# Will this change to a Trainium2 kernel pass its check?

The kernel runs 3 model parts in a row (granite350, mixerl, yuan) on the 8 cores of one Trainium2 chip. It is written with Tile and Bass and kept as a source tree under src/, which a build step joins into one file. The check builds it, runs it in the instruction-level simulator with the race detector on, and compares the outputs with a reference. The source before the change passes.

## The change

~~~diff
--- a/src/granite350/front.py
+++ b/src/granite350/front.py
@@ -55,7 +55,7 @@
     for h in range(2):
         S.pe.wait(S.dve, flipped[h])
         done = accumulate(S, nc, ar.bank(2)[:, 0:256], [(m.hT[:, i, :], w[:, i, :]) for i in range(4 * h, 4 * h + 4)], first=h == 0, last=h == 1)
-    warm.keep(S, nc, k, 5, 14)
+    warm.keep(S, nc, k, 5, 22)
     S.dve.wait(S.pe, done)
     S.dve.wait(S.pool, r1)
     a, b = m.rope_a[:, 0:256], m.rope_b[:, 0:256]
--- a/src/granite350/mlp.py
+++ b/src/granite350/mlp.py
@@ -103,7 +103,7 @@
 def output(S, nc, k, e):
     m, own = k.g, rows(e, True)
     k.y0_ready = []
-    for n, (line, eng) in enumerate(((S.dve, nc.vector), (S.pool, nc.gpsimd))):
+    for n, (line, eng) in enumerate(((S.dve, nc.vector), ((S.pool, nc.gpsimd), (S.dve, nc.vector))[e])):
         half = slice(512 * n, 512 * n + 512)
         k.y0_ready.append((line, line.settle(eng.tensor_tensor(m.y0[own, half], m.got[own, half], m.x1[own, half], op=ALU.add))))
         S.leave(line, m.y0, m.got, m.x1)
--- a/src/granite350/order.py
+++ b/src/granite350/order.py
@@ -19,7 +19,8 @@
         query.run(S, nc, k)
     for out, src in ((g.kall, g.kr), (g.vall, g.v)):
         ex.send(out[:], src[:], **rows_to_all)
-    k.stream.batch("w_o1", gains[1], rows, *own, "w_down1", sent=(g.kr, g.v))
+    k.stream.batch("w_q1", sent=(g.kr,))
+    k.stream.batch("w_o1", gains[1], rows, *own, "w_down1", sent=(g.v,))
     with k.beats.section("granite_own") as S:
         attention.run(S, nc, k)
         mixout.run(S, nc, k)
--- a/src/mixerl/channels.py
+++ b/src/mixerl/channels.py
@@ -3,29 +3,30 @@
 from src.common.types import ACT, BF, F32
 from src.mixerl import config as C
 from src.yuan import fold as yuan_fold
-NORM_BANKS = (4, 5, 4)
+NORM_BANKS = (6, 7, 6)
 def factors(S, nc, k):
     m, c = k.m, k.consts
     for j in range(C.TILES):
         last = nc.vector.bn_aggr(m.small[:, 16 * j : 16 * j + 2], m.x2full[:, :, 384 + 12 * j : 396 + 12 * j].bitcast(F32))
     came = S.dve.mark(last)
     S.pe.wait(S.dve, came)
-    warm.keep(S, nc, k, 7, 12)
+    warm.keep(S, nc, k, 5, 12)
     S.pool.wait(S.dve, came)
     var = m.small[:, 0 : 16 * C.TILES].rearrange("p (j s) -> p j s", s=16)[:, :, 1]
     S.dve.wait(S.pool, norms.rsqrt(S, nc, var, var, 1.0, C.EPS, c.half[:].broadcast_to((128, C.TILES))))
-def norm(S, nc, k, tiles):
-    m, c, ar = k.m, k.consts, k.arena
-    for j in tiles:
-        src = m.x2full[:, :, 128 * j : 128 * j + 128]
-        h = S.dve.mark(norms.apply(nc, m.hj[j][:].rearrange("p (c f) -> p c f", c=8), src, m.small[:, 16 * j : 16 * j + 2]))
-        S.pe.wait(S.dve, h)
-        out = ar.bank(NORM_BANKS[j]).bitcast(BF)
-        cols = m.hj[j][:].rearrange("p (q i) -> p i q", i=8)
-        t = transpose.blocks(S, nc, c.ident, [out[:, 128 * i : 128 * i + 128] for i in range(8)], [cols[:, i, :] for i in range(8)])
-        line, copy = ((S.act, nc.scalar.copy), (S.dve, nc.vector.tensor_copy))[j > 0]
-        line.wait(S.pe, t)
-        k.hT_ready[j] = (line, line.mark(copy(m.hT[:, :, 128 * j : 128 * j + 128], out.rearrange("p (i t) -> p i t", i=8))))
+def apply(S, nc, k, j):
+    m = k.m
+    src = m.x2full[:, :, 128 * j : 128 * j + 128]
+    return S.dve.mark(norms.apply(nc, m.hj[j][:].rearrange("p (c f) -> p c f", c=8), src, m.small[:, 16 * j : 16 * j + 2]))
+def turn(S, nc, k, j, normed):
+    m, c = k.m, k.consts
+    S.pe.wait(S.dve, normed)
+    out = k.arena.bank(NORM_BANKS[j]).bitcast(BF)
+    cols = m.hj[j][:].rearrange("p (q i) -> p i q", i=8)
+    t = transpose.blocks(S, nc, c.ident, [out[:, 128 * i : 128 * i + 128] for i in range(8)], [cols[:, i, :] for i in range(8)])
+    line, copy = ((S.act, nc.scalar.copy), (S.dve, nc.vector.tensor_copy))[j > 0]
+    line.wait(S.pe, t)
+    k.hT_ready[j] = (line, line.mark(copy(m.hT[:, :, 128 * j : 128 * j + 128], out.rearrange("p (i t) -> p i t", i=8))))
 def up(S, nc, k, group):
     m, ar = k.m, k.arena
     w = k.stream.tiles["m_up"]
@@ -57,24 +58,26 @@
     k.hT_ready = {}
     scaled = yuan_fold.scale(S, nc, k, 3)
     factors(S, nc, k)
-    norm(S, nc, k, C.FIRST)
+    for j in C.FIRST:
+        turn(S, nc, k, j, apply(S, nc, k, j))
+    normed = apply(S, nc, k, 2)
     S.dve.wait(S.act, scaled)
     yuan_fold.add(S, nc, k, 3)
     up(S, nc, k, C.FIRST)
+    turn(S, nc, k, 2, normed)
     for j in C.FIRST:
         down(S, nc, k, j)
     k.gelu_done = []
-    S.leave(S.pe, m.hT, c.ident, c.zeros, k.stream.tiles["m_up"], *ar.pairs[0:2], *m.hj[0:2])
+    S.leave(S.pe, m.hT, c.ident, c.zeros, k.stream.tiles["m_up"], *ar.pairs[0:2], *m.hj)
     S.leave(S.act, m.hT, m.gc, m.b_up, *ar.pairs[0:2])
-    S.leave(S.dve, m.x2full, m.hT, m.small, *ar.pairs[0:2], *m.hj[0:2])
+    S.leave(S.dve, m.x2full, m.hT, m.small, *ar.pairs[0:2], *m.hj)
     S.leave(S.pool, m.small, c.half)
 def last(S, nc, k):
-    m, c, ar = k.m, k.consts, k.arena
-    norm(S, nc, k, C.LAST)
+    m, ar = k.m, k.arena
+    k.hT_ready = {j: (S.act, 0) for j in C.LAST}
     up(S, nc, k, C.LAST)
     k.gelu_done = []
     nc.scalar.preload_act_table(ACT.Silu)
-    S.leave(S.pe, m.hT, m.gc, c.ident, k.stream.tiles["m_up"], *ar.pairs[0:3], m.hj[2])
+    S.leave(S.pe, m.hT, m.gc, k.stream.tiles["m_up"], *ar.pairs[0:2])
     S.leave(S.act, m.gc, m.b_up, *ar.pairs[0:2])
-    S.leave(S.dve, m.x2full, m.hT, m.small, m.hj[2], ar.pairs[2])
 
--- a/src/mixerl/order.py
+++ b/src/mixerl/order.py
@@ -25,8 +25,10 @@
     with section("granite_late_down") as S:
         mlp.late_down(S, nc, k)
     yuan_fold.section(k, 2, 3)
+    with section("yuan_pad") as S:
+        yuan_hidden.pad_weights(S, nc, k)
     ex.pair(g.got[mlp.rows(mlp.LATE, True), :], g.part[mlp.rows(mlp.LATE, False), :])
-    warm.waiting(k, 6, 12)
+    warm.waiting(k, 5, 12)
     k.stream.batch("y_in6", sent=(m.x2b,))
     with section("mixer_channels") as S:
         channels.first(S, nc, k)
@@ -35,19 +37,17 @@
     k.stream.batch("y_in7", sent=m.part[0:2])
     with section("mixer_last") as S:
         channels.last(S, nc, k)
-    yuan_fold.section(k, 4, 5)
-    warm.waiting(k, 7, 8)
+    with section("granite_late_output") as S:
+        mlp.output(S, nc, k, mlp.LATE)
     with section("mixer_output") as S:
         output.first(S, nc, k)
     ex.gather_rows(m.y1[0], m.y1o[0])
-    with section("yuan_pad") as S:
-        yuan_hidden.pad_weights(S, nc, k)
     k.stream.batch("y_down2", sent=m.y1o[0:1])
     with section("mixer_down2") as S:
         channels.down(S, nc, k, 2)
     ex.scatter(m.got[2], m.part[2])
-    yuan_fold.section(k, 5, 8)
-    with section("granite_late_output") as S:
-        mlp.output(S, nc, k, mlp.LATE)
-    warm.waiting(k, 7, 20)
+    with section("yuan_fold7") as S:
+        yuan_fold.on_pool(S, nc, k, 7)
+    yuan_fold.section(k, 4, 7)
+    warm.waiting(k, 7, 16)
 
--- a/src/yuan/fold.py
+++ b/src/yuan/fold.py
@@ -15,6 +15,12 @@
     w, first, second = _halves(k, i)
     S.dve.mark(nc.vector.scalar_tensor_tensor(first, first, k.g_y[:, i : i + 1], second, op0=ALU.mult, op1=ALU.add))
     S.leave(S.dve, w, k.consts.cols)
+def on_pool(S, nc, k, i):
+    w, first, second = _halves(k, i)
+    S.pool.settle(nc.gpsimd.tensor_scalar(second, second, k.g_y[:, 8 + i : 9 + i], None, op0=ALU.mult))
+    S.pool.settle(nc.gpsimd.tensor_scalar(first, first, k.g_y[:, i : i + 1], None, op0=ALU.mult))
+    S.pool.mark(nc.gpsimd.tensor_tensor(first, first, second, op=ALU.add))
+    S.leave(S.pool, w, k.consts.cols)
 def section(k, a, b, scaled=False):
     with k.beats.section(f"yuan_fold{a}") as S:
         for i in range(a, b):
--- a/src/yuan/plan.py
+++ b/src/yuan/plan.py
@@ -37,5 +37,5 @@
         for q in range(2):
             a, n = C.HID[2 * i + q]
             parts.append((w["w_down"][a : a + n, :], lambda t, q=q, n=n: t[0:n, q, :]))
-        stream.add(f"y_down{i}", [128, 2, C.DIM], parts, slot=(11, 12, 10)[i])
+        stream.add(f"y_down{i}", [128, 2, C.DIM], parts, slot=(11, 10, 12)[i])
 
~~~

## Review

The diff moves the third norm of src/mixerl/channels.py into first, puts the transposes into banks 6, 7, 6 and gives last a placeholder hT_ready of (S.act, 0). Starting from that hunk: which banks, waits and marks do factors, norm, up, down and last use before the change?

~~~text
$ cat -n src/mixerl/channels.py | sed -n '1,80p'
1	from src.common import norms, transpose, warm
2	from src.common.matmul import accumulate
3	from src.common.types import ACT, BF, F32
4	from src.mixerl import config as C
5	from src.yuan import fold as yuan_fold
6	NORM_BANKS = (4, 5, 4)
7	def factors(S, nc, k):
8	    m, c = k.m, k.consts
9	    for j in range(C.TILES):
10	        last = nc.vector.bn_aggr(m.small[:, 16 * j : 16 * j + 2], m.x2full[:, :, 384 + 12 * j : 396 + 12 * j].bitcast(F32))
11	    came = S.dve.mark(last)
12	    S.pe.wait(S.dve, came)
13	    warm.keep(S, nc, k, 7, 12)
14	    S.pool.wait(S.dve, came)
15	    var = m.small[:, 0 : 16 * C.TILES].rearrange("p (j s) -> p j s", s=16)[:, :, 1]
16	    S.dve.wait(S.pool, norms.rsqrt(S, nc, var, var, 1.0, C.EPS, c.half[:].broadcast_to((128, C.TILES))))
17	def norm(S, nc, k, tiles):
18	    m, c, ar = k.m, k.consts, k.arena
19	    for j in tiles:
20	        src = m.x2full[:, :, 128 * j : 128 * j + 128]
21	        h = S.dve.mark(norms.apply(nc, m.hj[j][:].rearrange("p (c f) -> p c f", c=8), src, m.small[:, 16 * j : 16 * j + 2]))
22	        S.pe.wait(S.dve, h)
23	        out = ar.bank(NORM_BANKS[j]).bitcast(BF)
24	        cols = m.hj[j][:].rearrange("p (q i) -> p i q", i=8)
25	        t = transpose.blocks(S, nc, c.ident, [out[:, 128 * i : 128 * i + 128] for i in range(8)], [cols[:, i, :] for i in range(8)])
26	        line, copy = ((S.act, nc.scalar.copy), (S.dve, nc.vector.tensor_copy))[j > 0]
27	        line.wait(S.pe, t)
28	        k.hT_ready[j] = (line, line.mark(copy(m.hT[:, :, 128 * j : 128 * j + 128], out.rearrange("p (i t) -> p i t", i=8))))
29	def up(S, nc, k, group):
30	    m, ar = k.m, k.arena
31	    w = k.stream.tiles["m_up"]
32	    for j in group:
33	        S.pe.wait(*k.hT_ready[j])
34	    cols = slice(128 * group[0], 128 * group[-1] + 128)
35	    k.gelu_done = []
36	    for n in range(4):
37	        out = ar.bank(n)[:, 0 : 128 * len(group)]
38	        t = accumulate(S, nc, out, [(w[:, i, 128 * n : 128 * n + 128], m.hT[:, i, cols]) for i in range(8)])
39	        S.act.wait(S.pe, t)
40	        k.gelu_done.append(S.act.mark(nc.scalar.activation(m.gc[:, n, cols], out, ACT.Gelu_apprx_tanh, bias=m.b_up[:, n : n + 1])))
41	def down(S, nc, k, j):
42	    m, ar = k.m, k.arena
43	    w = k.stream.tiles["m_down"]
44	    for mark in k.gelu_done:
45	        S.pe.wait(S.act, mark)
46	    for n in range(2):
47	        out = ar.bank(4 + 2 * (j % 2) + n)
48	        t = accumulate(S, nc, out, [(m.gc[:, q, 128 * j : 128 * j + 128], w[:, q, 512 * n : 512 * n + 512]) for q in range(4)])
49	        line, copy = ((S.act, nc.scalar.copy), (S.dve, nc.vector.tensor_copy))[n]
50	        line.wait(S.pe, t)
51	        line.mark(copy(m.part[j][:, 4 * n : 4 * n + 4, :], out.rearrange("p (c f) -> p c f", c=4)))
52	    S.leave(S.pe, m.gc, w, ar.pairs[2 + j % 2])
53	    S.leave(S.act, m.part[j], ar.pairs[2 + j % 2])
54	    S.leave(S.dve, m.part[j], ar.pairs[2 + j % 2])
55	def first(S, nc, k):
56	    m, c, ar = k.m, k.consts, k.arena
57	    k.hT_ready = {}
58	    scaled = yuan_fold.scale(S, nc, k, 3)
59	    factors(S, nc, k)
60	    norm(S, nc, k, C.FIRST)
61	    S.dve.wait(S.act, scaled)
62	    yuan_fold.add(S, nc, k, 3)
63	    up(S, nc, k, C.FIRST)
64	    for j in C.FIRST:
65	        down(S, nc, k, j)
66	    k.gelu_done = []
67	    S.leave(S.pe, m.hT, c.ident, c.zeros, k.stream.tiles["m_up"], *ar.pairs[0:2], *m.hj[0:2])
68	    S.leave(S.act, m.hT, m.gc, m.b_up, *ar.pairs[0:2])
69	    S.leave(S.dve, m.x2full, m.hT, m.small, *ar.pairs[0:2], *m.hj[0:2])
70	    S.leave(S.pool, m.small, c.half)
71	def last(S, nc, k):
72	    m, c, ar = k.m, k.consts, k.arena
73	    norm(S, nc, k, C.LAST)
74	    up(S, nc, k, C.LAST)
75	    k.gelu_done = []
76	    nc.scalar.preload_act_table(ACT.Silu)
77	    S.leave(S.pe, m.hT, m.gc, c.ident, k.stream.tiles["m_up"], *ar.pairs[0:3], m.hj[2])
78	    S.leave(S.act, m.gc, m.b_up, *ar.pairs[0:2])
79	    S.leave(S.dve, m.x2full, m.hT, m.small, m.hj[2], ar.pairs[2])
~~~

Channels lines 41-54 show down(1) writing banks 6 and 7 after waits on gelu_done alone, while the new turn of tile 2 has DVE copying out of bank 6. Open hazards: that overwrite, hT between sections, the (S.act, 0) wait, the w_q1 batch, the y_down slots. What defines wait, mark, leave, settle, accumulate, keep, batch and the pairs?

~~~text
$ grep -rnE 'def (wait|mark|leave|settle|section|accumulate|keep|waiting|batch|blocks|add|bank|apply|tiles|pad_weights|output|scale|rsqrt)\b|FIRST|LAST\b|pairs =|^class ' src
src/common/transpose.py:1:def blocks(S, nc, ident, out, sources):
src/common/warm.py:1:def keep(S, nc, k, bank, count):
src/common/warm.py:9:def waiting(k, bank, count):
src/common/section.py:1:class Line:
src/common/section.py:4:    def mark(self, inst):
src/common/section.py:8:    def settle(self, inst):
src/common/section.py:11:    def wait(self, line, n):
src/common/section.py:15:class Section:
src/common/section.py:29:    def leave(self, line, *tensors):
src/common/section.py:32:class Beats:
src/common/section.py:36:    def section(self, name):
src/common/arena.py:9:class Arena:
src/common/arena.py:19:        self.pairs = [nc.alloc_psum_tensor(f"pair{i}", [128, 1024], F32) for i in range(4)]
src/common/arena.py:29:    def bank(self, i):
src/common/arena.py:31:class Region:
src/common/stream.py:4:class Stream:
src/common/stream.py:9:    def add(self, name, shape, parts, slot=None):
src/common/stream.py:11:    def batch(self, *items, sent=()):
src/common/consts.py:3:class Consts:
src/common/matmul.py:1:def accumulate(S, nc, out, pairs, first=True, last=True):
src/common/exchange.py:4:class Exchange:
src/common/norms.py:7:def rsqrt(S, nc, out, in_, scale, eps, half):
src/common/norms.py:17:def apply(nc, out, src, stats):
src/granite350/query.py:5:class State:
src/granite350/mlp.py:26:            pairs = [(x[:, 4 * h + i, :], w[:, i, 512 * n : 512 * n + 512]) for i in range(4)]
src/granite350/mlp.py:58:        pairs = [(k.g.hidT[:, 2 * e + f, i, :], w[:, i, 512 * n : 512 * n + 512]) for i in range(4)]
src/granite350/mlp.py:103:def output(S, nc, k, e):
src/build.py:43:class Module:
src/mixerl/config.py:5:FIRST, LAST = (0, 1), (2,)
src/mixerl/order.py:33:    for j in C.FIRST:
src/mixerl/channels.py:60:    norm(S, nc, k, C.FIRST)
src/mixerl/channels.py:63:    up(S, nc, k, C.FIRST)
src/mixerl/channels.py:64:    for j in C.FIRST:
src/mixerl/channels.py:73:    norm(S, nc, k, C.LAST)
src/mixerl/channels.py:74:    up(S, nc, k, C.LAST)
src/mixerl/fold.py:15:def scale(S, nc, k):
src/yuan/fold.py:9:def scale(S, nc, k, i):
src/yuan/fold.py:14:def add(S, nc, k, i):
src/yuan/fold.py:18:def section(k, a, b, scaled=False):
src/yuan/hidden.py:42:    pairs = [ar.pairs[i] for i in RING]
(41 lines in all)
~~~

The grep showed the definitions: Line and Section in src/common/section.py, FIRST (0, 1) and LAST (2,) in src/mixerl/config.py. This read follows S.wait, S.mark and S.leave of the diff: what exactly does a wait count, and what does leave do?

~~~text
$ cat -n src/common/section.py | sed -n '1,75p'
1	class Line:
2	    def __init__(self, eng, sem):
3	        self.eng, self.sem, self.n, self.met = eng, sem, 0, {}
4	    def mark(self, inst):
5	        inst.then_inc(self.sem, 1)
6	        self.n += 1
7	        return self.n
8	    def settle(self, inst):
9	        self.wait(self, self.mark(inst))
10	        return self.n
11	    def wait(self, line, n):
12	        if n > self.met.get(line, 0):
13	            self.eng.wait_ge(line.sem, n)
14	            self.met[line] = n
15	class Section:
16	    def __init__(self, tc, sems, name):
17	        self.tc, self.name, self.done = tc, name, {}
18	        nc = tc.nc
19	        self.pe, self.act, self.dve, self.pool = (Line(e, s) for e, s in zip((nc.tensor, nc.scalar, nc.vector, nc.gpsimd), sems))
20	    def __enter__(self):
21	        self.body = self.tc.tile_critical(name=self.name, done=self.done)
22	        self.body.__enter__()
23	        return self
24	    def __exit__(self, *exc):
25	        for line in (self.pe, self.act, self.dve, self.pool):
26	            if line.n:
27	                self.done.setdefault((line.sem, line.n), [])
28	        return self.body.__exit__(*exc)
29	    def leave(self, line, *tensors):
30	        if line.n:
31	            self.done.setdefault((line.sem, line.n), []).extend(t[:] for t in tensors)
32	class Beats:
33	    def __init__(self, tc):
34	        self.tc, self.k = tc, 0
35	        self.sets = [[tc.alloc_semaphore(f"{e}{i}") for e in ("pe", "act", "dve", "pool")] for i in range(2)]
36	    def section(self, name):
37	        self.k += 1
38	        return Section(self.tc, self.sets[self.k % 2], name)
~~~

Section.py lines 11-14 show a wait counts marks of one named line alone, so a wait on an ACT mark is not itself a wait on a DVE mark. Leave only fills the done map of the section. Following the accumulate call of channels.py line 48: does src/common/matmul.py add any wait of its own before the first write to a bank?

~~~text
$ cat -n src/common/matmul.py | sed -n '1,30p'
1	def accumulate(S, nc, out, pairs, first=True, last=True):
2	    n = len(pairs)
3	    for i, (lhsT, rhs) in enumerate(pairs):
4	        inst = nc.tensor.matmul(out, lhsT=lhsT, rhs=rhs, start=first and i == 0, stop=last and i == n - 1)
5	    return S.pe.mark(inst)
~~~

The section lines left open which waits turn and down inherit. From the transpose.blocks call of the diff's turn: does src/common/transpose.py make PE wait for anything before it returns the mark that the DVE copy out of bank 6 waits for?

~~~text
$ cat -n src/common/transpose.py | sed -n '1,30p'
1	def blocks(S, nc, ident, out, sources):
2	    for o, s in zip(out, sources):
3	        last = nc.tensor.transpose(o, s, ident[:])
4	    return S.pe.mark(last)
~~~

Matmul.py lines 1-5 and transpose.py lines 1-4 add no wait, so bank 6 in down(1) has no PE wait on the DVE copy. From the ar.bank calls and pairs in the diff: does bank 6 of src/common/arena.py really give the same bytes in turn and in down, half of pair 3?

~~~text
$ cat -n src/common/arena.py | sed -n '1,60p'
1	from src.common.types import F32, U8
2	SLOT, SLOTS = 8192, 13
3	RING, CONST, RECV, WORK = 0, 106496, 110592, 163328
4	END = 212832
5	CELLS = dict(
6	    x=2048, y0=2048, hT=2048, rope_a=4096, rope_b=4096, kr=512, v=512, qr=2048, vx=4160, kT=8192, qT=4096, p=4096,
7	    mixT=2048, mixN=2048, small=512, small2=512, xs=2080, xo=2080, part=2048,
8	)
9	class Arena:
10	    def __init__(self, nc, stack):
11	        self.nc = nc
12	        self.base = -(-nc.sbuf_base // 32) * 32
13	        stack.enter_context(nc.sbuf_tensor("arena", [128, END], U8))
14	        at, self.cells = WORK, {}
15	        for name, size in CELLS.items():
16	            self.cells[name] = (at, at + size)
17	            at += size
18	        assert at <= END, at
19	        self.pairs = [nc.alloc_psum_tensor(f"pair{i}", [128, 1024], F32) for i in range(4)]
20	    def place(self, name, shape, dtype, offset):
21	        return self.nc.alloc_sbuf_tensor_at(name, list(shape), dtype, offset=self.base + offset)
22	    def cell(self, cell, name, shape, dtype, at=0, wide=False):
23	        a, b = self.cells[cell]
24	        size = 4 if dtype == F32 else 2
25	        for d in shape[1:]:
26	            size *= d
27	        assert wide or a + at + size <= b, (name, at, size)
28	        return self.place(name, shape, dtype, a + at)
29	    def bank(self, i):
30	        return self.pairs[i // 2][:, 512 * (i % 2) : 512 * (i % 2) + 512]
31	class Region:
32	    def __init__(self, arena, start, end):
33	        self.arena, self.at, self.end = arena, start, end
34	    def __call__(self, name, shape, dtype, size):
35	        n = size
36	        for d in shape[1:]:
37	            n *= d
38	        t = self.arena.place(name, shape, dtype, self.at)
39	        self.at += -(-n // 32) * 32
40	        assert self.at <= self.end, (name, self.at, self.end)
41	        return t
~~~

Arena.py lines 29-30 place bank 6 in the first half of pair 3 whoever asks, so turn and down share it. Next hazard, from the diff's added w_q1 batch and y_down slot swap: how does src/common/stream.py place slots, and does a repeated or reordered item make the build refuse or block?

~~~text
$ cat -n src/common/stream.py | sed -n '1,60p'
1	from src.common.arena import SLOT, SLOTS
2	from src.common.types import BF
3	RINGS = 16
4	class Stream:
5	    def __init__(self, arena, tc):
6	        self.tc, self.nc, self.arena, self.n, self.batches = tc, tc.nc, arena, 0, 0
7	        self.sems = [tc.alloc_semaphore(f"ring{i}") for i in range(RINGS)]
8	        self.plan, self.tiles = [], {}
9	    def add(self, name, shape, parts, slot=None):
10	        self.plan.append((name, shape, parts, len(self.plan) % SLOTS if slot is None else slot))
11	    def batch(self, *items, sent=()):
12	        self.batches += 1
13	        done = {}
14	        with self.tc.tile_critical(name=f"stream{self.batches}", done=done):
15	            if sent:
16	                self.nc.sync.clobber_nop([self.nc.sync.lower_ap(b[:]) for b in sent])
17	            for item in items:
18	                for eng, tile, sem, copies in self._upto(item) if isinstance(item, str) else [item]:
19	                    for out, src in copies:
20	                        eng.dma_start(out=out, in_=src).then_inc(sem, 16)
21	                    done.setdefault((sem, 16 * len(copies)), []).extend([tile[:], *(b[:] for b in sent)])
22	                    sent = ()
23	    def place(self, n):
24	        name, shape, parts, slot = self.plan[n]
25	        if name not in self.tiles:
26	            self.tiles[name] = self.arena.place(name, shape, BF, SLOT * slot)
27	        return self.tiles[name]
28	    def _upto(self, last):
29	        name = None
30	        while name != last:
31	            name, shape, parts, slot = self.plan[self.n]
32	            tile = self.place(self.n)
33	            yield self.nc.sync, tile, self.sems[self.n % RINGS], [(part(tile), src) for src, part in parts]
34	            self.n += 1
~~~

Stream.py lines 28-34 walk the plan forward to the named item, so a w_q1 already passed would run off the end, and slots are as set by add. From the diff's w_q1 and y_down items: in what order do the plan's add calls and the batch calls stand, so that each name lies ahead?

~~~text
$ grep -rnE 'stream\.add\(|\.batch\(|plan\.(add|stream|load|run)|w_q\{|"w_q1|slot=|tiles\["y_down|y_down' src
src/common/stream.py:9:    def add(self, name, shape, parts, slot=None):
src/setup.py:31:    granite_plan.loads(k.stream, k.w)
src/setup.py:32:    mixer_plan.loads(k.stream, mw, "m_up")
src/setup.py:33:    granite_plan.loads_down(k.stream, k.w)
src/setup.py:34:    yuan_plan.loads_in(k.stream, yw, range(0, 2))
src/setup.py:35:    mixer_plan.loads(k.stream, mw, "m_tok")
src/setup.py:36:    yuan_plan.loads_in(k.stream, yw, range(2, 4))
src/setup.py:37:    mixer_plan.loads(k.stream, mw, "m_down")
src/setup.py:38:    yuan_plan.loads_in(k.stream, yw, range(4, 8))
src/setup.py:39:    yuan_plan.loads_down(k.stream, yw)
src/granite350/query.py:35:    wq = k.stream.tiles[f"w_q{n}"]
src/granite350/order.py:13:    k.stream.batch(gains[0], x, "w_k", cos, sin, "w_v")
src/granite350/order.py:22:    k.stream.batch("w_o1", gains[1], rows, *own, "w_down1", sent=(g.kr, g.v))
src/granite350/order.py:28:    k.stream.batch("y_in3", sent=(*g.xs, g.fo))
src/granite350/plan.py:50:        stream.add(name, [128, 8, 256], [part])
src/granite350/plan.py:53:        stream.add(f"w_q{n}", [128, 8, 512], parts)
src/granite350/plan.py:60:        stream.add(f"w_o{kp}", [128, 4, 1024], [(wo[kp, kv], lambda t, kv=kv: t[64 * kv : 64 * kv + 64]) for kv in range(2)])
src/granite350/plan.py:63:            stream.add(f"{name}{h}", [128, 4, 1024], [(rows(name, h), lambda t: t[:])])
src/granite350/plan.py:67:        stream.add(f"w_down{f}", [128, 4, 1024], [(down[f], lambda t: t[:])])
src/granite350/attention.py:27:    S.leave(S.pe, m.hT, k.stream.tiles["w_q1"], m.kall, m.kT, m.kTp, m.qT, m.mrow, m.vx, m.qr, m.mixN, c.ident, c.zeros, *m.p)
src/mixerl/order.py:20:    k.stream.batch("m_down", sent=(m.hn, g.y0))
src/mixerl/order.py:30:    k.stream.batch("y_in6", sent=(m.x2b,))
src/mixerl/order.py:35:    k.stream.batch("y_in7", sent=m.part[0:2])
src/mixerl/order.py:45:    k.stream.batch("y_down2", sent=m.y1o[0:1])
src/mixerl/plan.py:39:        stream.add(name, *every[name])
src/yuan/plan.py:33:        stream.add(f"y_in{i}", [128, 4, C.OWN], parts)
src/yuan/plan.py:40:        stream.add(f"y_down{i}", [128, 2, C.DIM], parts, slot=(11, 12, 10)[i])
src/yuan/hidden.py:52:            w = k.stream.tiles[f"y_down{b // 2}"]
src/yuan/hidden.py:60:    S.leave(S.pe, m.hid, *[k.stream.tiles[f"y_down{i}"] for i in range(3)], pair)
~~~

The grep put the w_q line 53 of src/granite350/plan.py before w_o at line 60, and batch order.py line 13 stops at w_v; both are then likely ahead. From the moved sections of src/mixerl/order.py: which sections touch pairs or hT between first and last?

~~~text
$ cat -n src/mixerl/order.py | sed -n '1,56p'
1	from src.common import warm
2	from src.granite350 import mlp
3	from src.granite350.config import EARLY
4	from src.mixerl import channels, hand, output, tokens
5	from src.mixerl import config as C
6	from src.yuan import fold as yuan_fold
7	from src.yuan import hidden as yuan_hidden
8	def run(k):
9	    nc, g, m, ex, section = k.nc, k.g, k.m, k.ex, k.beats.section
10	    own = dict(rearrange="R (j i) (S f) -> S (i R) j f", sizes={"i": 16})
11	    with section("mixer_hand") as S:
12	        mlp.output(S, nc, k, mlp.EARLY)
13	        hand.run(S, nc, k)
14	    ex.send(m.ht[:], m.hn[0:EARLY, :], **own)
15	    ex.send(m.xt[:], g.y0[0:EARLY, :], **own)
16	    with section("granite_late_up") as S:
17	        mlp.late_up(S, nc, k)
18	        S.pool.mark(nc.gpsimd.tensor_copy(k.consts.ident32[:], k.consts.ident[:]))
19	        S.leave(S.pool, k.consts.ident, k.consts.ident32)
20	    k.stream.batch("m_down", sent=(m.hn, g.y0))
21	    with section("mixer_tokens") as S:
22	        tokens.run(S, nc, k)
23	    ex.gather_rows(m.x2full, m.x2b)
24	    yuan_fold.section(k, 1, 2)
25	    with section("granite_late_down") as S:
26	        mlp.late_down(S, nc, k)
27	    yuan_fold.section(k, 2, 3)
28	    ex.pair(g.got[mlp.rows(mlp.LATE, True), :], g.part[mlp.rows(mlp.LATE, False), :])
29	    warm.waiting(k, 6, 12)
30	    k.stream.batch("y_in6", sent=(m.x2b,))
31	    with section("mixer_channels") as S:
32	        channels.first(S, nc, k)
33	    for j in C.FIRST:
34	        ex.scatter(m.got[j], m.part[j])
35	    k.stream.batch("y_in7", sent=m.part[0:2])
36	    with section("mixer_last") as S:
37	        channels.last(S, nc, k)
38	    yuan_fold.section(k, 4, 5)
39	    warm.waiting(k, 7, 8)
40	    with section("mixer_output") as S:
41	        output.first(S, nc, k)
42	    ex.gather_rows(m.y1[0], m.y1o[0])
43	    with section("yuan_pad") as S:
44	        yuan_hidden.pad_weights(S, nc, k)
45	    k.stream.batch("y_down2", sent=m.y1o[0:1])
46	    with section("mixer_down2") as S:
47	        channels.down(S, nc, k, 2)
48	    ex.scatter(m.got[2], m.part[2])
49	    yuan_fold.section(k, 5, 8)
50	    with section("granite_late_output") as S:
51	        mlp.output(S, nc, k, mlp.LATE)
52	    warm.waiting(k, 7, 20)
~~~

Order.py lines 31-37 show no beats section between mixer_channels and mixer_last; the new turn of tile 2 and down(1) both stand in first, so bank 6 in down(1) is settled inside mixer_channels. The move of yuan_pad before line 28 opens another hazard, an overwrite of a slot's earlier owner: which y_down tiles does src/yuan/hidden.py use?

~~~text
$ cat -n src/yuan/hidden.py | sed -n '1,62p'
1	from src.common.matmul import accumulate
2	from src.common.types import ACT, ALU
3	from src.results import blank
4	from src.yuan import config as C
5	from src.yuan import norm
6	RING = (0, 1, 3)
7	def run(S, nc, k):
8	    m, ar = k.y, k.arena
9	    k.hid_done, marks = [], []
10	    w = [k.stream.tiles[f"y_in{i}"] for i in range(8)]
11	    for mark in k.yT_ready:
12	        S.pe.wait(*mark)
13	    def product(b, q):
14	        a, n = C.HID[b]
15	        if b >= 3:
16	            S.pe.wait(S.dve, k.hid_done[b - 3])
17	        out = ar.bank(2 * RING[b % 3] + q)[0:n, 0:256]
18	        marks.append(accumulate(S, nc, out, [(w[i][:, q, a : a + n], m.yT[:, i, :]) for i in range(8)]))
19	    pad_units(S, nc, k)
20	    S.dve.wait(S.pool, S.pool.n)
21	    blank(S, nc, *m.y2)
22	    for b, q in ((0, 0), (0, 1), (1, 0)):
23	        product(b, q)
24	    norm.factors(S, nc, k)
25	    product(1, 1)
26	    for q in range(2):
27	        product(2, q)
28	    S.dve.wait(S.act, k.rb_ready)
29	    for b, (a, n) in enumerate(C.HID):
30	        gate, up = (ar.bank(2 * RING[b % 3] + q)[0:n, 0:256] for q in range(2))
31	        tg, tu, sg = (x[b % 2][0:n, :] for x in (m.tg, m.tu, m.sg))
32	        S.dve.wait(S.pe, marks[2 * b])
33	        S.act.wait(S.dve, S.dve.mark(nc.vector.tensor_tensor(tg, gate, m.rb[0:n, :], op=ALU.mult)))
34	        s = S.act.mark(nc.scalar.activation(sg, tg, ACT.Silu))
35	        S.dve.wait(S.pe, marks[2 * b + 1])
36	        S.dve.settle(nc.vector.tensor_tensor(tu, up, m.rb[0:n, :], op=ALU.mult))
37	        S.dve.wait(S.act, s)
38	        k.hid_done.append(S.dve.mark(nc.vector.tensor_tensor(m.hid[0:n, b, :], tu, sg, op=ALU.mult)))
39	        if b + 3 < len(C.HID):
40	            for q in range(2):
41	                product(b + 3, q)
42	    pairs = [ar.pairs[i] for i in RING]
43	    S.leave(S.pe, m.yT, *w, *pairs)
44	    S.leave(S.act, *m.sg, *m.tg)
45	    S.leave(S.dve, m.rb, m.hid, *m.tg, *m.tu, *m.sg, *pairs)
46	def down(S, nc, k, t, h, first=False):
47	    m, ar = k.y, k.arena
48	    last = len(C.HID) - 1
49	    for n, q in enumerate((2 * h, 2 * h + 1)):
50	        bank = ar.bank(4 * (1 - t) + q)
51	        for b in range(last + 1):
52	            w = k.stream.tiles[f"y_down{b // 2}"]
53	            if first:
54	                S.pe.wait(S.dve, k.hid_done[b])
55	            inst = nc.tensor.matmul(bank, lhsT=m.hid[:, b, 128 * t : 128 * t + 128], rhs=w[:, b % 2, 512 * q : 512 * q + 512], start=b == 0, stop=b == last)
56	        line, copy = ((S.act, nc.scalar.copy), (S.dve, nc.vector.tensor_copy))[n]
57	        line.wait(S.pe, S.pe.mark(inst))
58	        line.mark(copy(m.part[2 * t + h][:, 512 * n : 512 * n + 512], bank))
59	    pair = ar.pairs[2 * (1 - t) + h]
60	    S.leave(S.pe, m.hid, *[k.stream.tiles[f"y_down{i}"] for i in range(3)], pair)
61	    S.leave(S.act, m.part[2 * t + h], pair)
62	    S.leave(S.dve, m.part[2 * t + h], pair)
~~~

Hidden.py lines 1-62 did not show the body of pad_weights, which the diff's yuan_pad section calls; lines 52-55 read each y_down tile. Reading on in the same file: which tile and partitions does it pad, from which plan index, and on which engine?

~~~text
$ cat -n src/yuan/hidden.py | sed -n '63,90p'
63	def pad_weights(S, nc, k):
64	    w = k.stream.place(len(k.stream.plan) - 1)
65	    _zeros(S, nc, w[:, 1, :])
66	    S.leave(S.pool, w)
67	def pad_units(S, nc, k):
68	    _zeros(S, nc, k.y.hid[:, 5, :])
69	    S.leave(S.pool, k.y.hid)
70	def _zeros(S, nc, rows):
71	    S.pool.wait(S.pool, S.pool.n)
72	    for a, b in ((32, 64), (64, 128)):
73	        S.pool.settle(nc.gpsimd.memset(rows[a:b], 0.0))
~~~

Hidden.py lines 63-66 zero part of the last planned tile, y_down2, on Pool; the diff puts it in slot 12. The owner of slot 12 decides this: from the plan names seen, where does w_down1 fall, and which section leaves it?

~~~text
$ grep -rnE 'def loads|w_down|def late_down|def output|for (name|kp|n|f|h|i|q|eng)\b.* in .*:$|stream\.add|y0_ready|S\.leave\(S\.pe' src/granite350
src/granite350/query.py:25:    S.leave(S.pe, m.hT, m.qr, c.ident, c.zeros, *ar.pairs, w_q, w_v)
src/granite350/probs.py:12:    for i, pack in enumerate(PACKS):
src/granite350/mlp.py:21:    for h in range(2):
src/granite350/mlp.py:25:        for n in range(2):
src/granite350/mlp.py:28:    S.leave(S.pe, x, *[k.stream.tiles[f"{name}{h}"] for h in range(2)], k.arena.pairs[BANKS[name][0] // 2])
src/granite350/mlp.py:32:    for n in range(2):
src/granite350/mlp.py:39:    for n in range(2):
src/granite350/mlp.py:54:    for f in range(2):
src/granite350/mlp.py:55:        w = k.stream.tiles[f"w_down{f}"]
src/granite350/mlp.py:81:    for n in range(2):
src/granite350/mlp.py:83:    S.leave(S.pe, m.hidT, *m.hid, k.consts.ident, *[k.stream.tiles[f"w_down{h}"] for h in range(2)], *ar.pairs)
src/granite350/mlp.py:91:    for n in range(2):
src/granite350/mlp.py:93:    S.leave(S.pe, *m.hid, k.consts.ident, ar.pairs[2])
src/granite350/mlp.py:96:def late_down(S, nc, k):
src/granite350/mlp.py:98:    for n in range(2):
src/granite350/mlp.py:100:    S.leave(S.pe, m.hidT, *[k.stream.tiles[f"w_down{h}"] for h in range(2)], ar.pairs[3])
src/granite350/mlp.py:103:def output(S, nc, k, e):
src/granite350/mlp.py:105:    k.y0_ready = []
src/granite350/mlp.py:106:    for n, (line, eng) in enumerate(((S.dve, nc.vector), (S.pool, nc.gpsimd))):
src/granite350/mlp.py:108:        k.y0_ready.append((line, line.settle(eng.tensor_tensor(m.y0[own, half], m.got[own, half], m.x1[own, half], op=ALU.add))))
src/granite350/order.py:22:    k.stream.batch("w_o1", gains[1], rows, *own, "w_down1", sent=(g.kr, g.v))
src/granite350/front.py:46:    for h in range(2):
src/granite350/front.py:55:    for h in range(2):
src/granite350/front.py:70:    S.leave(S.pe, m.x, w)
src/granite350/mixout.py:11:    for kp, n in ((0, 0), (1, None), (0, 1), (1, 0), (1, 1)):
src/granite350/mixout.py:21:    S.leave(S.pe, *[k.stream.tiles[f"w_o{n}"] for n in range(2)])
src/granite350/mixout.py:23:    for n in range(2):
src/granite350/mixout.py:27:    for n in range(2):
src/granite350/mixout.py:33:        for n in range(2):
src/granite350/mixout.py:44:    for n in range(2):
src/granite350/mixout.py:62:    S.leave(S.pe, m.mixT, m.x1b, c.ident, c.zeros, *ar.pairs)
src/granite350/plan.py:45:def loads(stream, w):
src/granite350/plan.py:50:        stream.add(name, [128, 8, 256], [part])
src/granite350/plan.py:53:        stream.add(f"w_q{n}", [128, 8, 512], parts)
src/granite350/plan.py:59:    for kp in range(2):
src/granite350/plan.py:60:        stream.add(f"w_o{kp}", [128, 4, 1024], [(wo[kp, kv], lambda t, kv=kv: t[64 * kv : 64 * kv + 64]) for kv in range(2)])
src/granite350/plan.py:61:    for name in ("w_gate", "w_up"):
src/granite350/plan.py:62:        for h in range(2):
src/granite350/plan.py:63:            stream.add(f"{name}{h}", [128, 4, 1024], [(rows(name, h), lambda t: t[:])])
src/granite350/plan.py:64:def loads_down(stream, w):
(45 lines in all)
~~~

The grep showed late_down leaving both w_down tiles at mlp.py line 100, before the new yuan_pad. With w_k and w_v likely the two adds of plan.py line 50, w_down1 likely has slot 12. The bank 6 overwrite should fire on the lines read; Tile's handling of sections, the fold on Pool and warm.py stay unread. What does the check report?

## Verdict

1. The change applies norm 2 early, and turn transposes it into bank 6 (NORM_BANKS 6, 7, 6) inside mixer_channels, between up and the downs; DVE copies bank 6 to m.hT (j > 0).
2. Before, NORM_BANKS was 4, 5, 4. Tiles 0 and 1 were copied out before up, whose PE waits on hT_ready (channels.py 32-33) covered those copies. Tile 2 used bank 4 in the later mixer_last section.
3. Now down(1) writes bank 4 + 2*1 + 0 = 6 (line 47). Arena.py 29-30 gives both users the same half of pair 3. PE waits in down are gelu_done marks on ACT (44-45). Accumulate (matmul.py 1-5) adds none, and a Line wait counts marks of the named line alone (section.py 11-14); ACT made the gelu_done marks without having waited for the copy. The wait on normed is an earlier DVE mark than the copy. Down(0) makes DVE wait for PE, never PE for DVE. The copy's read and the first matmul of down(1) are unordered: this should fire.
4. The placeholder (S.act, 0) emits no wait; hT was left on DVE by first, so the section boundary likely orders it.
5. Stream.py 28-34 walks forward; w_q1 (plan.py 53) precedes w_o1 (60), so the batch likely builds. Padding slot 12 follows late_down's leave of w_down1 (mlp.py 100), likely safe.
6. Open, weighed lower: section parity and the Pool fold of tile 7, whose definitions were not all read. The bank 6 race weighs most.

Forecast: data race.

## The check

~~~text
tile_stack_granite350_mixerl_yuan.py: 42 modules, 1443 lines
E   concourse.bass_interp.WorkerRaceCondition: Worker process crashed during simulation: 1 (exit code 1), 2 (exit code 1), 3 (exit code 1), 4 (exit code 1), 5 (exit code 1), 6 (exit code 1), 7 (exit code 1), 8 (exit code 1)
E   Worker 1 raised bass_rust.PsumBankConflict: PSUM bank conflict (core 0): PE WRITE(pair3) and the earlier DVE READ(pair3) both use PSUM bank 6, partitions 0-31, and nothing orders them: the earlier instruction is DVE instruction #121 and engine PE is only synchronized with DVE instructions through #119. Two engines may not access one 2048-byte PSUM bank within the same 32-partition quadrant at the same time, reads included and whether or not their bytes overlap (here partitions 0-127 on DVE and 0-127 on PE): the bank is one single-ported RAM per partition and the hardware does not arbitrate. On trn2 the NEFF runs to completion and NRT reports TRAINIUM_NC_ERROR_TYPE_PSUM_COLLISION (NRT_EXEC_COMPLETED_WITH_ERR, code 1004), a colliding read can return corrupted data and a colliding Activation or DVE write is mostly dropped; measured for every pairing of a PE write, an Activation read or write and a DVE read or write in one block, clean across quadrants and across banks. Order the two with a semaphore wait, or put them on different banks. (neuron-cc's scheduler fences such pairs, in a
E   Prior Instruction I-2182 : DVE TensorCopy wait:S[pe1]>=98 out=[dt.bfloat16@timed_kernel/m_hT_139_set+256:[[3072, 128], [384, 8], [1, 128]]] in=[dt.bfloat16@pair3_set:[[2048, 128], [1, 1024]]]  update:S[dve1]++1 layer=timed_kernel
E   Current Instruction I-2199 :  PE Matmult out=[dt.float32@pair3_set:[[1024, 128], [1, 512]]] in=[dt.bfloat16@timed_kernel/m_down_1796_set:[[4096, 128], [1, 512]], dt.bfloat16@timed_kernel/m_gc_140_set+128:[[1536, 128], [1, 128]]] start_tensor_calc=True stop_tensor_calc=False tile_size=(128, 128) tile_position=(0, 0)  layer=timed_kernel
E   Prior READ AP: PhysicalAccessPattern(ap=[[2048, 128], [1, 1024]], offset=0, dtype=dt.bfloat16, dynamic_ap_info=None, memref='pair3', memsetref='pair3_set', shape_register=None, bass_ap=None)
E   Current WRITE AP: PhysicalAccessPattern(ap=[[1024, 128], [1, 512]], offset=0, dtype=dt.float32, dynamic_ap_info=None, memref='pair3', memsetref='pair3_set', shape_register=None, bass_ap=None)
E   Prior Instruction Traceback:
E     File "test_sim_stack_granite350_mixerl_yuan.py", line 1161, in test_tile_stack_granite350_mixerl_yuan
E       _rtest()
E     File "test_sim_stack_granite350_mixerl_yuan.py", line 867, in test_tile_stack_granite350_mixerl_yuan
E       _ret = tile_stack_granite350_mixerl_yuan_kernel(tc, ins, outs)
E     File "src/main.py:11, in tile_stack_granite350_mixerl_yuan_kernel
E       schedule__run(tc, ins, outs)
E     File "src/schedule.py:10, in schedule__run
E       mixerl_order__run(k)
E     File "src/mixerl/order.py:34, in mixerl_order__run
E       mixerl_channels__first(S, nc, k)
E     File "src/mixerl/channels.py:67, in mixerl_channels__first
E       mixerl_channels__turn(S, nc, k, 2, normed)
E     File "src/mixerl/channels.py:29, in mixerl_channels__turn
E       k.hT_ready[j] = (line, line.mark(copy(m.hT[:, :, 128 * j : 128 * j + 128], out.rearrange("p (i t) -> p i t", i=8))))
E   Current Instruction Traceback:
E     File "test_sim_stack_granite350_mixerl_yuan.py", line 1161, in test_tile_stack_granite350_mixerl_yuan
E       _rtest()
E     File "test_sim_stack_granite350_mixerl_yuan.py", line 867, in test_tile_stack_granite350_mixerl_yuan
E       _ret = tile_stack_granite350_mixerl_yuan_kernel(tc, ins, outs)
E     File "src/main.py:11, in tile_stack_granite350_mixerl_yuan_kernel
E       schedule__run(tc, ins, outs)
E     File "src/schedule.py:10, in schedule__run
E       mixerl_order__run(k)
E     File "src/mixerl/order.py:34, in mixerl_order__run
E       mixerl_channels__first(S, nc, k)
E     File "src/mixerl/channels.py:69, in mixerl_channels__first
E       mixerl_channels__down(S, nc, k, j)
E     File "src/mixerl/channels.py:49, in mixerl_channels__down
E       t = common_matmul__accumulate(S, nc, out, [(m.gc[:, q, 128 * j : 128 * j + 128], w[:, q, 512 * n : 512 * n + 512]) for q in range(4)])
E     File "src/common/matmul.py:4, in common_matmul__accumulate
E       inst = nc.tensor.matmul(out, lhsT=lhsT, rhs=rhs, start=first and i == 0, stop=last and i == n - 1)
E   (The other workers' errors are in this exception's `raised`, and on stderr.)
1 failed
~~~

## Finding the cause

The check answered with a PSUM bank 6 conflict: DVE instruction 121, the hT copy of turn, against a matmul of down, with PE synchronized to DVE only through 119. From the traceback lines in first: where do turn and the two downs stand now, and which wait could close the gap?

~~~text
$ cat -n src/mixerl/channels.py | sed -n '18,84p'
18	    m = k.m
19	    src = m.x2full[:, :, 128 * j : 128 * j + 128]
20	    return S.dve.mark(norms.apply(nc, m.hj[j][:].rearrange("p (c f) -> p c f", c=8), src, m.small[:, 16 * j : 16 * j + 2]))
21	def turn(S, nc, k, j, normed):
22	    m, c = k.m, k.consts
23	    S.pe.wait(S.dve, normed)
24	    out = k.arena.bank(NORM_BANKS[j]).bitcast(BF)
25	    cols = m.hj[j][:].rearrange("p (q i) -> p i q", i=8)
26	    t = transpose.blocks(S, nc, c.ident, [out[:, 128 * i : 128 * i + 128] for i in range(8)], [cols[:, i, :] for i in range(8)])
27	    line, copy = ((S.act, nc.scalar.copy), (S.dve, nc.vector.tensor_copy))[j > 0]
28	    line.wait(S.pe, t)
29	    k.hT_ready[j] = (line, line.mark(copy(m.hT[:, :, 128 * j : 128 * j + 128], out.rearrange("p (i t) -> p i t", i=8))))
30	def up(S, nc, k, group):
31	    m, ar = k.m, k.arena
32	    w = k.stream.tiles["m_up"]
33	    for j in group:
34	        S.pe.wait(*k.hT_ready[j])
35	    cols = slice(128 * group[0], 128 * group[-1] + 128)
36	    k.gelu_done = []
37	    for n in range(4):
38	        out = ar.bank(n)[:, 0 : 128 * len(group)]
39	        t = accumulate(S, nc, out, [(w[:, i, 128 * n : 128 * n + 128], m.hT[:, i, cols]) for i in range(8)])
40	        S.act.wait(S.pe, t)
41	        k.gelu_done.append(S.act.mark(nc.scalar.activation(m.gc[:, n, cols], out, ACT.Gelu_apprx_tanh, bias=m.b_up[:, n : n + 1])))
42	def down(S, nc, k, j):
43	    m, ar = k.m, k.arena
44	    w = k.stream.tiles["m_down"]
45	    for mark in k.gelu_done:
46	        S.pe.wait(S.act, mark)
47	    for n in range(2):
48	        out = ar.bank(4 + 2 * (j % 2) + n)
49	        t = accumulate(S, nc, out, [(m.gc[:, q, 128 * j : 128 * j + 128], w[:, q, 512 * n : 512 * n + 512]) for q in range(4)])
50	        line, copy = ((S.act, nc.scalar.copy), (S.dve, nc.vector.tensor_copy))[n]
51	        line.wait(S.pe, t)
52	        line.mark(copy(m.part[j][:, 4 * n : 4 * n + 4, :], out.rearrange("p (c f) -> p c f", c=4)))
53	    S.leave(S.pe, m.gc, w, ar.pairs[2 + j % 2])
54	    S.leave(S.act, m.part[j], ar.pairs[2 + j % 2])
55	    S.leave(S.dve, m.part[j], ar.pairs[2 + j % 2])
56	def first(S, nc, k):
57	    m, c, ar = k.m, k.consts, k.arena
58	    k.hT_ready = {}
59	    scaled = yuan_fold.scale(S, nc, k, 3)
60	    factors(S, nc, k)
61	    for j in C.FIRST:
62	        turn(S, nc, k, j, apply(S, nc, k, j))
63	    normed = apply(S, nc, k, 2)
64	    S.dve.wait(S.act, scaled)
65	    yuan_fold.add(S, nc, k, 3)
66	    up(S, nc, k, C.FIRST)
67	    turn(S, nc, k, 2, normed)
68	    for j in C.FIRST:
69	        down(S, nc, k, j)
70	    k.gelu_done = []
71	    S.leave(S.pe, m.hT, c.ident, c.zeros, k.stream.tiles["m_up"], *ar.pairs[0:2], *m.hj)
72	    S.leave(S.act, m.hT, m.gc, m.b_up, *ar.pairs[0:2])
73	    S.leave(S.dve, m.x2full, m.hT, m.small, *ar.pairs[0:2], *m.hj)
74	    S.leave(S.pool, m.small, c.half)
75	def last(S, nc, k):
76	    m, ar = k.m, k.arena
77	    k.hT_ready = {j: (S.act, 0) for j in C.LAST}
78	    up(S, nc, k, C.LAST)
79	    k.gelu_done = []
80	    nc.scalar.preload_act_table(ACT.Silu)
81	    S.leave(S.pe, m.hT, m.gc, k.stream.tiles["m_up"], *ar.pairs[0:2])
82	    S.leave(S.act, m.gc, m.b_up, *ar.pairs[0:2])
~~~

The read showed turn(2) at channels.py line 67, down(0) and down(1) in the loop at lines 68-69, and hT_ready[2] set by line 29 without a PE wait in first. The patch makes PE wait for that mark just before down(1). Does the check then pass?

The message names DVE instruction 121, the TensorCopy of turn(2) from bank 6 to m.hT (channels.py line 29), and a PE matmul of down (line 49) into bank 6, with PE synchronized to DVE only through 119. The change set NORM_BANKS to 6, 7, 6 and put turn(2) between up and the downs (line 67). down(1) takes bank 4 + 2*1 + 0 = 6. Its PE waits (lines 45-46) are gelu_done marks on ACT. The last DVE mark PE met is normed (line 23), made before the copy. Down(0) makes DVE wait for PE, not PE for DVE. Before, tile 2 was transposed in mixer_last, into bank 4. PE thus starts overwriting bank 6 with nothing ordering it after the copy.

~~~diff
--- a/src/mixerl/channels.py
+++ b/src/mixerl/channels.py
@@ -65,8 +65,9 @@
     yuan_fold.add(S, nc, k, 3)
     up(S, nc, k, C.FIRST)
     turn(S, nc, k, 2, normed)
-    for j in C.FIRST:
-        down(S, nc, k, j)
+    down(S, nc, k, 0)
+    S.pe.wait(*k.hT_ready[2])
+    down(S, nc, k, 1)
     k.gelu_done = []
     S.leave(S.pe, m.hT, c.ident, c.zeros, k.stream.tiles["m_up"], *ar.pairs[0:2], *m.hj)
     S.leave(S.act, m.hT, m.gc, m.b_up, *ar.pairs[0:2])
~~~

The check likely passes. PE waits for the DVE copy before its first matmul into bank 6, while the matmuls of down(0) into banks 4 and 5 still go ahead of that wait. The copy itself waits for the transposes alone, which PE issues earlier, so no cycle arises.

~~~text
tile_stack_granite350_mixerl_yuan.py: 42 modules, 1444 lines
Relative error of output 0 in the simulator: 1.542e-03
Relative error of output 1 in the simulator: 3.785e-03
Relative error of output 2 in the simulator: 4.904e-03
1 passed
~~~

## Why

In `src/mixerl/channels.py` the change runs turn(2) in `first`, between `up` and the downs. Its transposes land in bank 6, the first half of `pair3`, and DVE copies them to `m.hT`. down(1) then writes bank 6, but PE waits there for `gelu_done` marks of ACT, which do not cover that copy. The failing run reports a `PsumBankConflict`: the copy is DVE instruction 121, while PE is synchronized with DVE only through 119. Adding `S.pe.wait(*k.hT_ready[2])` between down(0) and down(1), with the rest of the change kept, made the check pass.

Within `mixer_channels`, down's reuse of a bank that had held transposes held where PE had first waited for the mark of the copy into `m.hT`, and failed for tile 2, where the latest DVE mark PE had waited for, `normed`, preceded the copy.

Read before the verdict: src/mixerl/channels.py:1-80, src/common/section.py:1-75, src/common/matmul.py:1-30, src/common/transpose.py:1-30, src/common/arena.py:1-60, src/common/stream.py:1-60, src/mixerl/order.py:1-56, src/yuan/hidden.py:1-62, src/yuan/hidden.py:63-90.
